# Will this change to a Trainium2 kernel pass its check?

The kernel runs 3 model parts in a row (bertl, mixerl, mpt1b) on the 8 cores of one Trainium2 chip. It is written with Tile and Bass and kept as a source tree under src/, which a build step joins into one file. The check builds it, runs it in the instruction-level simulator with the race detector on, and compares the outputs with a reference. The source before the change passes.

## The change

~~~diff
--- a/src/common/mlp.py
+++ b/src/common/mlp.py
@@ -28,17 +28,21 @@
     out = hid[:, m].rearrange("p g t -> p (g t)").rearrange("p (j r q) -> p r j q", r=8, q=q)
     b = cols[:, col + m : col + m + 1] if cols is not None else 0.0
     return s.act.mark(k.nc.scalar.activation(out=out, in_=bank.rearrange("p (r j q) -> p r j q", r=8, q=q), func=ACT.Gelu_apprx_tanh, bias=b))
-def ups(k, w, x, hid, cols, col, pairs):
-    a = k.a
+def ups(k, w, x, hid, cols, col, pair):
     n = 8 * x.shape[3]
+    per = 512 // n
+    pair = k.a.pairs[pair]
     with Section(k, "ups") as s:
-        for m in range(hid.shape[1]):
-            pair = a.pairs[pairs[m // 2]]
-            full = s.pe.mark(_sum(k, pair[:, m % 2, :n], w, [x], m, 0, x.shape[2]))
-            e = _gelu(k, pair[:, m % 2, :n], full, hid, m, cols, col, 16)
-            s.ends(e, pair) if m % 2 else None
+        for first in range(0, hid.shape[1], per):
+            ms = range(first, min(first + per, hid.shape[1]))
+            parts = [pair[:, first // per, i * n : i * n + n] for i in range(len(ms))]
+            for m, part in zip(ms, parts):
+                mm = _sum(k, part, w, [x], m, 0, x.shape[2])
+            full = s.pe.mark(mm)
+            for m, part in zip(ms, parts):
+                e = _gelu(k, part, full, hid, m, cols, col, 16)
         s.ends(full, w, x)
-        s.ends(e, hid, cols)
+        s.ends(e, pair, hid, cols)
 def up(k, w, x, hid, m, cols, col, wm=None, begun=None, q=16):
     a = k.a
     xs = x if isinstance(x, list) else [x]
--- a/src/schedule.py
+++ b/src/schedule.py
@@ -89,7 +89,7 @@
             down(k, "wd", f"hidA{c}", at, f"part{j}", drips)
             send_part(k, link, f"rp{j}", f"part{j}", early if j < 4 else None)
         for c in range(2):
-            mlp.ups(k, a["wu"], a[f"allxA{c}"], a[f"hidA{c}"], a["cols0"], bertl.COL["b_up"], (2 * c, 2 * c + 1))
+            mlp.ups(k, a["wu"], a[f"allxA{c}"], a[f"hidA{c}"], a["cols0"], bertl.COL["b_up"], c)
             k.stream.drip(1)
         part(0, 1)
         outproj.project_b(k)
@@ -108,7 +108,7 @@
         units(3, range(4))
         secondnorm.add_kept(k)
         part(5)
-        for tiles, drips in (([0, 1, 2, 3], 0), ([4], 0), ([5], 5)):
+        for tiles, drips in (([0, 1, 2, 3], 0), ([4], 0), ([5], 7)):
             secondnorm.add_up(k, "A", tiles)
             k.stream.drip(drips)
         secondnorm.second_norm(k, "A")
@@ -119,7 +119,7 @@
         for i in range(2):
             for m in range(4):
                 up(k, "wu", f"allxB{i}", f"hidB{i}", m, "bertl")
-        down(k, "wd", "hidB0", 0, "part6", drips=1)
+        down(k, "wd", "hidB0", 0, "part6")
         gain.fold(k, "cwu", "cols1", mixerl.COL["g_c0"], mixerl.COL["b_c0"], mixerl.COL["b_c0up"], 0)
         tokenmix.mix(k)
         link.scatter(a["ot"][:], a["o2"][:], "R (S q) j c -> S (j q) (R c)", hold=True, S=8, q=16)
@@ -130,9 +130,7 @@
         behind = link.group(4)
         down(k, "wd", "hidB0", 1, "part7")
         channelnorm.norm(k)
-        k.stream.drip(4)
-        for j in (6, 7):
-            send_part(k, link, f"rp{j}", f"part{j}", behind)
+        k.stream.drip(3)
         down(k, "wd", "hidB1", 0, "part8")
         warm(k, 4, 0)
         channelnorm.flip(k)
@@ -141,8 +139,6 @@
         channelnorm.keep(k)
         down(k, "wd", "hidB1", 1, "part9")
         warm(k, 4, 0)
-        for j in (8, 9):
-            send_part(k, link, f"rp{j}", f"part{j}", behind)
         early = link.group(3)
         folds = iter(range(16))
         def unit(name, n_folds, drips=0):
@@ -165,6 +161,8 @@
             unit((2, m), 1)
         for j in range(1, 4):
             unit(j, 1)
+        for j in range(6, 10):
+            send_part(k, link, f"rp{j}", f"part{j}", behind)
         finish.add_kept(k)
         unit((3, 0), 0)
         finish.add_first(k)
~~~

## Review

The diff moves the sends of parts 6 to 9 later in src/schedule.py, changes three drip counts and regroups the banks in mlp.ups. This read of src/schedule.py: where is send_part defined?

~~~text
$ cat -n src/schedule.py | sed -n '1,80p'
1	from concourse.mybir import EngineType
2	from src.bertl import config as bertl
3	from src.bertl import loads as bertl_loads
4	from src.bertl import outproj, residual, secondnorm
5	from src.bertl import plan as bertl_plan
6	from src.bertl.attention import group_a, group_b
7	from src.common import consts, gain, layout, mlp, plan, rows, stream
8	from src.common.arena import Arena, plan_of
9	from src.common.ctx import Ctx
10	from src.common.exchange import Link
11	from src.common import output
12	from src.common.section import Sems
13	from src.common.warm import warm
14	from src.mixerl import channelnorm, finish, tokenmix, tokennorm
15	from src.mixerl import config as mixerl
16	from src.mixerl import loads as mixerl_loads
17	from src.mixerl import plan as mixerl_plan
18	from src.mpt1b import config as mpt1b
19	from src.mpt1b import finish as mpt1b_finish
20	from src.mpt1b import fold, norm
21	from src.mpt1b import loads as mpt1b_loads
22	from src.mpt1b import plan as mpt1b_plan
23	def run(tc, ins, outs):
24	    k = Ctx(tc, ins, outs)
25	    k.a = Arena(tc.nc, plan_of([plan.PLAN, bertl_plan.PLAN, mixerl_plan.PLAN, mpt1b_plan.PLAN]))
26	    k.sems, k.stream = Sems(tc), stream.Stream(k)
27	    k.every = output.buffers(k)
28	    with tc.manual_schedule():
29	        tc.nc.scalar.preload_act_table_set("natural_log_exp_and_others")
30	        bertl_loads.head(k)
31	        rows.table(k, 4)
32	        consts.matrices(k)
33	        bertl_loads.value_bias(k)
34	        consts.other_heads(k)
35	        mixerl_loads.rows(k)
36	        bertl_loads.rest(k)
37	        bertl_loads.vectors(k, "vecs1", mixerl.VECS)
38	        mixerl_loads.weights(k)
39	        rows.broadcast(k, *("r_" + n for n, _ in (*bertl_loads.ROWS, *mixerl_loads.ROWS)))
40	        bertl_loads.own_rows(k)
41	        mixerl_loads.later(k)
42	        for part in ((0, 1), (0, 0), (1, 0), (1, 1)):
43	            mpt1b_loads.up(k, *part)
44	        mpt1b_loads.down(k)
45	        first_link(k)
46	        second_link(k)
47	        third_link(k)
48	        fourth_link(k)
49	def up(k, w, x, hid, m, layer, drips=0):
50	    cols, col = ("cols0", bertl.COL["b_up"]) if layer == "bertl" else ("cols1", mixerl.COL["b_c0up"])
51	    mlp.up(k, k.a[w], k.a[x], k.a[hid], m, k.a[cols], col)
52	    k.stream.drip(drips)
53	def down(k, w, hid, j, part, drips=0):
54	    mlp.down(k, k.a[w], k.a[hid], j, k.a[part])
55	    k.stream.drip(drips)
56	def send_part(k, link, dst, src, group=None):
57	    link.scatter(k.a[dst][:], k.a[src][:], "R (S q) n -> S (R q) n", group=group, S=8)
58	def rows_out(k, link, i, first, last, src):
59	    output.gather_rows(link, k.every[i][128 * first : 128 * last, :], src)
60	def store_tiles(k, i, first, last):
61	    out, src = (t[128 * first : 128 * last, :].rearrange("(a e) c -> e a c", e=16) for t in (k.outs[i], k.every[i]))
62	    output.store(k, out, src)
63	def first_link(k):
64	    a = k.a
65	    with Link(k, "attention", 5, [a[n][:] for n in ("recvA", "recvB", *(f"allxA{c}" for c in range(3)))]) as link:
66	        group_a(k)
67	        k.pid = k.nc.sync.partition_id()
68	        k.pid_both = k.nc.partition_id([EngineType.SP, EngineType.Activation])
69	        link.scatter(a["recvA"][:], a["mixA"][:], "R p S t -> S p R t")
70	        k.stream.drip(10)
71	        residual.start_a(k)
72	        group_b(k)
73	        for c in range(3):
74	            link.gather(a[f"allxA{c}"][:], a[f"x1TA{c}"][:], "R p k t -> S p R k t")
75	        link.scatter(a["recvB"][:], a["mixB"][:], "R p S t -> S p R t")
76	        k.nc.scalar.preload_act_table_set("gelu_apprx_tanh_and_others")
77	        residual.biases(k)
78	        residual.keep(k, "A")
79	def second_link(k):
80	    a = k.a
~~~

Lines 1-78 gave send_part (line 56), a link.scatter with a group, and the import of Link from src.common.exchange; they did not show the hunks. This read of the following lines asks where the old send places stand and where the drips fall.

~~~text
$ cat -n src/schedule.py | sed -n '79,158p'
79	def second_link(k):
80	    a = k.a
81	    outs = [a[n][:] for n in ("allxA3", "allxB0", "allxB1", *(f"rp{j}" for j in range(6)), "ht", "ot")]
82	    with Link(k, "tokens", 10, [*outs, k.every[0][0:768, :]]) as link:
83	        def units(c, ms, drips=0):
84	            for m in ms:
85	                up(k, "wu", f"allxA{c}", f"hidA{c}", m, "bertl", drips)
86	        early = link.group(4)
87	        def part(j, drips=0):
88	            c, at = layout.chunk(j, bertl.CHUNKS)
89	            down(k, "wd", f"hidA{c}", at, f"part{j}", drips)
90	            send_part(k, link, f"rp{j}", f"part{j}", early if j < 4 else None)
91	        for c in range(2):
92	            mlp.ups(k, a["wu"], a[f"allxA{c}"], a[f"hidA{c}"], a["cols0"], bertl.COL["b_up"], (2 * c, 2 * c + 1))
93	            k.stream.drip(1)
94	        part(0, 1)
95	        outproj.project_b(k)
96	        k.stream.drip(2)
97	        part(1, 1)
98	        units(2, (0, 1), 1)
99	        outproj.flip_b(k)
100	        for name in ("A3", "B0", "B1"):
101	            link.gather(a["allx" + name][:], a["x1T" + name][:], "R p k t -> S p R k t")
102	        consts.columns(k, "vecs1", "cols1", 6)
103	        consts.selectors(k)
104	        residual.keep(k, "B")
105	        units(2, (2, 3))
106	        for j in range(2, 5):
107	            part(j)
108	        units(3, range(4))
109	        secondnorm.add_kept(k)
110	        part(5)
111	        for tiles, drips in (([0, 1, 2, 3], 0), ([4], 0), ([5], 5)):
112	            secondnorm.add_up(k, "A", tiles)
113	            k.stream.drip(drips)
114	        secondnorm.second_norm(k, "A")
115	        tokennorm.norm(k)
116	        link.scatter(a["ht"][:], a["h"][:], "R (j q) (S c) -> S (R q) j c", hold=True, S=8, q=16)
117	        for j in (0, 3):
118	            rows_out(k, link, 0, j, j + 3, a["y0A"][16 * j : 16 * j + 48])
119	        for i in range(2):
120	            for m in range(4):
121	                up(k, "wu", f"allxB{i}", f"hidB{i}", m, "bertl")
122	        down(k, "wd", "hidB0", 0, "part6", drips=1)
123	        gain.fold(k, "cwu", "cols1", mixerl.COL["g_c0"], mixerl.COL["b_c0"], mixerl.COL["b_c0up"], 0)
124	        tokenmix.mix(k)
125	        link.scatter(a["ot"][:], a["o2"][:], "R (S q) j c -> S (j q) (R c)", hold=True, S=8, q=16)
126	def third_link(k):
127	    a = k.a
128	    outs = (*(f"alln{c}" for c in range(4)), *(f"mrp{j}" for j in range(6)), *(f"rp{j}" for j in range(6, 10)), "palln0", "palln1")
129	    with Link(k, "channels", 11, [*(a[n][:] for n in outs), k.every[1][0:512, :]]) as link:
130	        behind = link.group(4)
131	        down(k, "wd", "hidB0", 1, "part7")
132	        channelnorm.norm(k)
133	        k.stream.drip(4)
134	        for j in (6, 7):
135	            send_part(k, link, f"rp{j}", f"part{j}", behind)
136	        down(k, "wd", "hidB1", 0, "part8")
137	        warm(k, 4, 0)
138	        channelnorm.flip(k)
139	        for c in range(4):
140	            link.gather(a[f"alln{c}"][:], a[f"n1T{c}"][:], "R p k t -> S p R k t")
141	        channelnorm.keep(k)
142	        down(k, "wd", "hidB1", 1, "part9")
143	        warm(k, 4, 0)
144	        for j in (8, 9):
145	            send_part(k, link, f"rp{j}", f"part{j}", behind)
146	        early = link.group(3)
147	        folds = iter(range(16))
148	        def unit(name, n_folds, drips=0):
149	            if isinstance(name, tuple):
150	                up(k, "cwu", f"alln{name[0]}", f"mhid{name[0]}", name[1], "mixerl", drips)
151	            else:
152	                c, at = layout.chunk(name)
153	                down(k, "cwd", f"mhid{c}", at, f"mpart{name}", drips)
154	                if name < 4:
155	                    send_part(k, link, f"mrp{name}", f"mpart{name}", early if name < 3 else None)
156	            for _ in range(n_folds):
157	                fold.fold(k, next(folds))
158	        for m in range(4):
~~~

The lines up to 78 ended in first_link, which drips 10 at line 70. This read of the tail of src/schedule.py, which holds the last hunk of the diff, asks what follows unit((2, m), 1) and who reads the rp tiles after the sends.

~~~text
$ cat -n src/schedule.py | sed -n '159,238p'
159	            unit((0, m), 1)
160	        unit((1, 0), 1)
161	        unit(0, 1)
162	        for m in range(1, 4):
163	            unit((1, m), 1)
164	        for m in range(4):
165	            unit((2, m), 1)
166	        for j in range(1, 4):
167	            unit(j, 1)
168	        finish.add_kept(k)
169	        unit((3, 0), 0)
170	        finish.add_first(k)
171	        finish.finish_first(k, lambda *sums: norm.norm(k, *sums))
172	        k.stream.drip(2)
173	        for m in range(1, 4):
174	            unit((3, m), 0)
175	        norm.flip(k)
176	        for h in range(2):
177	            link.gather(a[f"palln{h}"][:], a[f"pnT{h}"][:], "R p k t -> S p R k t")
178	        rows_out(k, link, 1, 0, 4, a["y1"][0:64])
179	        last = link.group(2)
180	        for j in (4, 5):
181	            unit(j, 0)
182	            send_part(k, link, f"mrp{j}", f"mpart{j}", last)
183	        k.stream.drip(6)
184	        for j in range(0, 6, 2):
185	            store_tiles(k, 0, j, j + 2)
186	        mpt1b_finish.odd_rows(k)
187	        secondnorm.add_up(k, "B", [6, 7, 8, 9])
188	        secondnorm.second_norm(k, "B")
189	def fourth_link(k):
190	    a = k.a
191	    assert not k.stream.waiting
192	    copies = ((i, j, j + 1) for i, j in (*((1, j) for j in range(4)), *((0, j) for j in range(6, 10)), (1, 4), (1, 5)))
193	    outs = [f"prp{i}" for i in range(len(mpt1b.PIECES))] + ["all_y2" + name for name, _, _ in mpt1b.PARTS]
194	    with Link(k, "mpt", 16, [*(a[n][:] for n in outs), k.every[0][768:1280, :], k.every[1][512:768, :]]) as link:
195	        rows_out(k, link, 0, 6, 10, a["y0B"][:])
196	        halves = [a[f"palln{h}"] for h in range(2)]
197	        started = [mlp.begin(k, a.pieces("pwu00", 4), halves, m) for m in range(2)]
198	        for m in range(8):
199	            mlp.up(k, a.pieces(f"pwu{m // 4}0", 4), halves, a["phid"], m, None, 0, wm=m % 4, begun=started[m] if m < 2 else None, q=mpt1b.Q)
200	            store_tiles(k, *next(copies))
201	        for i, (g, n, c0, _) in enumerate(mpt1b.PIECES):
202	            if i == 2:
203	                finish.finish_last(k)
204	                rows_out(k, link, 1, 4, 6, a["y1"][64:96])
205	            if i in (3, 4):
206	                store_tiles(k, *next(copies))
207	            mlp.down(k, a.pieces(f"pwd{n}", 4), a["phid"], g, a[f"ppart{i}"], c0)
208	            group = link.group(1 + (n == 0)) if n != 1 else group
209	            link.scatter(a[f"prp{i}"][:], a[f"ppart{i}"][:], "R (S x) n -> S (R x) n", group=group, S=8)
210	            for j in mpt1b.SUMS.get(i, ()):
211	                finish_piece(k, link, j)
212	def finish_piece(k, link, i):
213	    g, n, c0, w = mpt1b.PIECES[i]
214	    name, pieces, first = mpt1b.part(i)
215	    mpt1b_finish.finish(k, name, pieces, first)
216	    w, c0 = w * len(pieces), 512 * (n - len(pieces) + 1) + c0
217	    gathered = k.a["all_y2" + name][:]
218	    link.gather(gathered, k.a["y2" + name][16 * first : 16 * first + w // 8], "R (b x) c -> S (R x) (b c)", x=16)
219	    output.store(k, k.outs[2][128 * g : 128 * g + 128, c0 : c0 + w], gathered, act=i in (5, 7))
~~~

The sends of part6 to part9 stood at lines 134-145 and now follow the mrp sends of lines 166-167, before add_kept at 168; secondnorm.add_up at 187 covers tiles 6 to 9. The drip counts also change at lines 111, 122 and 133. What does stream.drip issue? Line 12 of the schedule names src.common.section; the stream class is opened here from line 7.

~~~text
$ cat -n src/common/stream.py | sed -n '1,75p'
1	RING = 8
2	class Stream:
3	    def __init__(self, k):
4	        self.k, self.n, self.waiting = k, 0, []
5	        self.ring, self.turn_of_ring = [k.tc.alloc_semaphore(f"load_{i}") for i in range(RING)], 0
6	        self.softs = 0
7	        self.gate_sem, self.gates = k.tc.alloc_semaphore("gate"), 0
8	    def _next(self, n=1):
9	        at = self.turn_of_ring
10	        self.turn_of_ring += n
11	        return [(at + i) % RING for i in range(n)]
12	    def _soft(self):
13	        self.softs += 1
14	        return self.k.tc.alloc_semaphore(f"load_soft{self.softs}")
15	    def _section(self, done):
16	        self.n += 1
17	        return self.k.tc.tile_critical(name=f"load{self.n}", done=done)
18	    def load(self, tensor, parts, queue=None):
19	        sem = self._soft() if queue is self.k.nc.gpsimd else self.ring[self._next()[0]]
20	        with self._section({(sem, 16 * len(parts)): [tensor[:]]}):
21	            for out, src in parts:
22	                (queue or self.k.nc.sync).dma_start(out=out, in_=src).then_inc(sem, 16)
23	    def indirect(self, tensors, start):
24	        sem = self._soft()
25	        with self._section({(sem, 16): [t[:] for t in tensors]}):
26	            start().then_inc(sem, 16)
27	    def rows(self, pairs):
28	        sem = self.ring[self._next()[0]]
29	        with self._section({(sem, 16 * len(pairs)): [t[:] for t, _ in pairs]}):
30	            for tensor, src in pairs:
31	                self.k.nc.sync.dma_start(out=tensor[0:1, :], in_=src[:].unsqueeze(0)).then_inc(sem, 16)
32	    def _pieces(self, tensor, src):
33	        kt, m = tensor.shape[1], tensor.shape[2]
34	        rows = src[:, :].rearrange("(k p) m -> p k m", p=128)
35	        step = max(1, 1024 // m)
36	        return [(tensor, tensor[:, i : i + step, :], rows[:, i : i + step, :]) for i in range(0, kt, step)]
37	    def _load(self, pieces, gate=False):
38	        k, sems, counts, done = self.k, self.ring, [0] * RING, {}
39	        with self._section(done):
40	            if gate:
41	                self._gate()
42	            for r, (tensor, out, src) in zip(self._next(len(pieces)), pieces):
43	                if counts[r]:
44	                    k.nc.sync.wait_ge(sems[r], counts[r])
45	                k.nc.sync.dma_start(out=out, in_=src).then_inc(sems[r], 16)
46	                counts[r] += 16
47	                done.setdefault((sems[r], counts[r]), []).append(tensor[:])
48	    def weight(self, tensor, src, when=None):
49	        (when or self.now)(self._pieces(tensor, src))
50	    def _gate(self):
51	        self.gates += 1
52	        self.k.nc.tensor.nop().then_inc(self.gate_sem, 1)
53	        self.k.nc.sync.wait_ge(self.gate_sem, self.gates)
54	    def turn(self):
55	        with self._section({}):
56	            self._gate()
57	    def now(self, pieces):
58	        self._load(list(pieces))
59	    def later(self, pieces):
60	        self.waiting += pieces
61	    def drip(self, n=1):
62	        if n and self.waiting:
63	            self._load(self.waiting[:n], True)
64	            del self.waiting[:n]
~~~

Lines 63-69, 82 and 129 of the schedule open the first three links with a name, a count and receive tiles, and group(4) is made at lines 86 and 130. This read of the Link class named in line 10 asks how a group counts its members and which semaphores it uses.

~~~text
$ cat -n src/common/exchange.py | sed -n '1,80p'
1	from src.common import layout
2	class Link:
3	    def __init__(self, k, name, sends, outs):
4	        self.k, self.name, self.n = k, name, 0
5	        self.guard = k.tc.collective(replica_groups=layout.GROUPS, shared_outs=outs, sems=sends)
6	    def __enter__(self):
7	        self.cc = self.guard.__enter__()
8	        self.k.link = self
9	        return self
10	    def __exit__(self, *exc):
11	        assert exc[0] or self.n == len(self.cc.sems), (self.name, self.n)
12	        return self.guard.__exit__(*exc)
13	    def group(self, n):
14	        self.n += 1
15	        return Group(self.cc.sems[self.n - 1], n)
16	    def _send(self, out, in_, hold, group, **word):
17	        group = group or self.group(1)
18	        inc = self.cc.remote_dma_broadcast_einops(out, in_, remote_sem=group.sem, **word)
19	        if group.add(inc, [out]) and hold is not None:
20	            self.cc.wait_inc(group.sem, group.total, acquire=group.outs, block_collective=hold)
21	        return group
22	    def landed(self, group):
23	        self.cc.wait_inc(group.sem, group.total, acquire=group.outs, block_collective=True)
24	    def scatter(self, out, in_, pattern, hold=False, group=None, **sizes):
25	        return self._send(out, in_, hold, group, rearrange=pattern, sizes=sizes or None)
26	    def gather(self, out, in_, pattern, hold=False, group=None, **sizes):
27	        return self._send(out, in_, hold, group, repeat=pattern, sizes=sizes or None)
28	class Group:
29	    def __init__(self, sem, n):
30	        self.sem, self.left, self.total, self.outs = sem, n, 0, []
31	    def add(self, inc, outs):
32	        self.left -= 1
33	        self.total += inc
34	        self.outs += outs
35	        return self.left == 0
~~~

The diff moves sends from part6 to part9 and shifts drips and banks; the schedule lines show the names of the tiles but not their memory. This grep over src asks where the part, rp, hid and pair tiles are declared and placed, and where the stream is fed.

~~~text
$ grep -rnE 'part\{|"part|rp\{|"rp|hidB|hidA|pairs|stream\.(add|put|later|feed|push)|stream\.waiting|allxB|allxA' src
src/mpt1b/norm.py:17:            bank = a.pairs[2][:, half, :256]
src/mpt1b/norm.py:28:            s.ends(e, a.pairs[2])
src/mpt1b/plan.py:21:    PLAN[f"prp{_i}"] = (100864 + _at, (128, _w), BF, 5, 5)
src/mpt1b/plan.py:22:    PLAN[f"ppart{_i}"] = (109056 + _at, (128, _w), BF, 5, 5)
src/mpt1b/finish.py:15:        bank, prps = a.bank(i)[:, :128], [a[f"prp{j}"] for j in pieces]
src/mpt1b/finish.py:25:        s.ends(e, a["odd"], a.pairs[i // 2])
src/mpt1b/loads.py:8:    k.stream.later(_up(k, h, i))
src/mpt1b/loads.py:11:        k.stream.later(_block(k, f"pwd{i}", k.ins["mpt1b_w_down"], 0, 512 * i))
src/bertl/secondnorm.py:13:                mm = nc.tensor.matmul(a.pairs[SUMS][:rows, n, :], lhsT=pick[:80, :rows], rhs=kept(k, g)[:, n * 512 : (n + 1) * 512], start=g == "A", stop=False)
src/bertl/secondnorm.py:14:        s.ends(s.pe.mark(mm), a.pairs[SUMS], a["ident"], a["sel5"], *(a[ROWS[g][1]] for g in "AB"))
src/bertl/secondnorm.py:20:            bank = a.pairs[SUMS][:rows, n, :]
src/bertl/secondnorm.py:22:                rhs = a[f"rp{j}"][:, n * 512 : (n + 1) * 512]
src/bertl/secondnorm.py:25:        s.ends(m, a.pairs[SUMS], a["sel"], *(a[f"rp{j}"] for j in js))
src/bertl/secondnorm.py:30:    x, t, ln, y0 = a.pairs[SUMS][:rows], a[sn][:rows], a[f"ln{2 + i}"], a["y0" + g]
src/bertl/secondnorm.py:40:            s.ends(m, a.pairs[SUMS])
src/bertl/secondnorm.py:46:        s.ends(m, a.pairs[SUMS]) if g == "A" else None
src/bertl/probs.py:24:            mm = nc.tensor.matmul(a.pairs[i][:, h, cols], lhsT=a[f"k{h}"][:, 128 * key : 128 * key + 128], rhs=a[f"q{h}"][:, queries], start=True, stop=True)
src/bertl/probs.py:27:    e = s.act.mark(nc.scalar.activation(out=a[f"p{slot}"][:, :, :w], in_=a.pairs[i][:, :, :w], func=ACT.Exp, scale=0.125))
src/bertl/plan.py:4:    "part": (4384, (128, 10, 2, 2), F32, 0, 1),
src/bertl/plan.py:42:    PLAN[f"allxA{_i}"] = (88576 + 2048 * _a, (128, 8, 8, 16 * (_b - _a)), BF, 0, 2)
src/bertl/plan.py:43:    PLAN[f"hidA{_i}"] = (203264 + 1024 * _a, (128, 4, _b - _a, 128), BF, 2, 2)
src/bertl/plan.py:46:    PLAN[f"allxB{_i}"] = (100864 + 4096 * _i, (128, 8, 8, 32), BF, 0, 3)
src/bertl/plan.py:47:    PLAN[f"hidB{_i}"] = (38912 + 2048 * _i, (128, 4, 2, 128), BF, 3, 3)
src/bertl/plan.py:56:    PLAN[f"part{_j}"] = (109056 + 2048 * _j, (128, 1024), BF, 2, 3)
src/bertl/plan.py:57:    PLAN[f"rp{_j}"] = (121344 + 2048 * _j, (128, 1024), BF, 1, 3)
src/bertl/plan.py:59:    PLAN[f"part{6 + _j}"] = (43008 + 2048 * _j, (128, 1024), BF, 3, 4)
src/bertl/plan.py:60:    PLAN[f"rp{6 + _j}"] = (100864 + 2048 * _j, (128, 1024), BF, 4, 4)
src/bertl/outproj.py:11:        bank = a.pairs[pair][:rows, n, :]
src/bertl/outproj.py:22:    x, marks = [a.pairs[pair][:rows, n, :] for n in range(2)], []
src/bertl/outproj.py:36:    s.ends(last if g == "A" else m, a.pairs[pair])
src/bertl/outproj.py:48:            s.ends(m, a.pairs[pair])
src/bertl/attention.py:49:    k.max_pairs, k.turn_banks = (0, 2), (2, 3)
src/bertl/attention.py:87:                s.ends(mark, a.pairs[bank // 2])
src/bertl/scores.py:8:        c = k.max_pairs[0]
src/bertl/scores.py:9:        k.max_pairs = (*k.max_pairs[1:], c)
src/bertl/scores.py:10:        pair = a.pairs[c]
src/bertl/scores.py:21:            out, src = a["part"][:, 5 * b + i0 + i, :, 0], pair[:]
src/bertl/scores.py:23:            out, src = a["part"][:, tiles, :, 1].rearrange("p t h -> p h t"), pair[:, :, : n * 128].rearrange("p h (t r) -> p h t r", t=n)
src/bertl/scores.py:29:    s.dve.wait(s.dve.mark(nc.vector.tensor_reduce(out=neg, in_=a["part"][:, tiles], axis=AX.X, op=ALU.max, negate=True)))
src/bertl/scores.py:32:    s.ends(low, *(a[name] for name in ("nm", "part", "neg")))
(98 lines in all)
~~~

drip takes the first n waiting pieces and puts a wait on the sync queue for the tensor engine (stream.py 50-64). A group waits on one semaphore after its last member (exchange.py 16-20). The grep places part6 to part9 from 43008 and rp6 to rp9 from 100864 (bertl/plan.py 56-60). Which tiles lie in those bytes and with what last two plan numbers?

~~~text
$ cat -n src/bertl/plan.py | sed -n '1,66p'
1	from src.bertl.config import CHUNKS
2	from src.common.ctx import BF, F32
3	PLAN = {
4	    "part": (4384, (128, 10, 2, 2), F32, 0, 1),
5	    "bv": (4544, (128, 128), BF, 0, 0),
6	    "neg": (4800, (128, 10, 2), F32, 0, 0),
7	    "wo": (34816, (128, 8, 1024), BF, 0, 2),
8	    "wu": (51200, (128, 8, 512), BF, 0, 3),
9	    "wd": (59392, (128, 4, 1024), BF, 0, 3),
10	    "recvA": (86016, (128, 8, 80), BF, 0, 1),
11	    "recvB": (87296, (128, 8, 80), BF, 0, 2),
12	    "y0B": (86016, (64, 1024), BF, 4, 5),
13	    "xT0": (129536, (128, 8, 640), BF, 0, 0),
14	    "xT1": (139776, (128, 8, 640), BF, 0, 0),
15	    "s": (133632, (128, 1024), F32, 1, 3),
16	    "t": (137728, (128, 1024), F32, 1, 3),
17	    "s2": (141824, (128, 1024), F32, 1, 4),
18	    "t2": (170496, (128, 1024), F32, 2, 4),
19	    "wq": (150016, (128, 8, 128), BF, 0, 0),
20	    "wk": (152064, (128, 8, 128), BF, 0, 0),
21	    "wv": (154112, (128, 8, 128), BF, 0, 0),
22	    "q0": (156160, (128, 1280), BF, 0, 1),
23	    "q1": (158720, (128, 1280), BF, 0, 1),
24	    "k0": (161280, (128, 1280), BF, 0, 1),
25	    "k1": (163840, (128, 1280), BF, 0, 1),
26	    "v": (168960, (128, 10, 256), BF, 0, 1),
27	    "nm": (174080, (128, 10, 128), BF, 0, 1),
28	    "mixA": (176640, (128, 8, 80), BF, 0, 1),
29	    "mixB": (177920, (128, 8, 80), BF, 0, 1),
30	    "xbB": (187904, (80, 1024), F32, 0, 2),
31	    "xoA": (202240, (80, 1024), BF, 0, 1),
32	    "xoB": (204288, (80, 1024), BF, 0, 1),
33	    "nrmB": (192000, (80, 1024), BF, 1, 2),
34	    "nrmA": (196096, (80, 1024), BF, 1, 2),
35	    "r_bab": (198144, (96, 1024), F32, 0, 2),
36	    "y0A": (209408, (96, 1024), BF, 2, 4),
37	}
38	for _i, _n in enumerate(("bo", "ga", "ba", "gm", "bm", "bd")):
39	    PLAN["r_" + _n] = (67584 + 2048 * _i, (96, 1024), BF, 0, 4 if _n in ("gm", "bm") else 2)
40	for _i, (_a, _b) in enumerate(CHUNKS):
41	    PLAN[f"x1TA{_i}"] = (206336 + 256 * _a, (128, 8, 16 * (_b - _a)), BF, 1, 1) if _a < 5 else (178176, (128, 8, 16), BF, 2, 2)
42	    PLAN[f"allxA{_i}"] = (88576 + 2048 * _a, (128, 8, 8, 16 * (_b - _a)), BF, 0, 2)
43	    PLAN[f"hidA{_i}"] = (203264 + 1024 * _a, (128, 4, _b - _a, 128), BF, 2, 2)
44	for _i in range(2):
45	    PLAN[f"x1TB{_i}"] = (202240 + 512 * _i, (128, 8, 32), BF, 2, 2)
46	    PLAN[f"allxB{_i}"] = (100864 + 4096 * _i, (128, 8, 8, 32), BF, 0, 3)
47	    PLAN[f"hidB{_i}"] = (38912 + 2048 * _i, (128, 4, 2, 128), BF, 3, 3)
48	for _i in range(4):
49	    PLAN[f"p{_i}"] = (109056 + 2048 * _i, (128, 2, 512), BF, 1, 1)
50	for _i, _n in enumerate(("ls", "rec")):
51	    PLAN[_n] = (117248 + 2048 * _i, (128, 512), F32, 1, 1)
52	    PLAN[_n + "1"] = (166400 + 1024 * _i, (128, 256), F32, 1, 1)
53	for _j in range(10):
54	    PLAN[f"x{_j}"] = (109056 + 2048 * _j, (128, 1024), BF, 0, 0)
55	for _j in range(6):
56	    PLAN[f"part{_j}"] = (109056 + 2048 * _j, (128, 1024), BF, 2, 3)
57	    PLAN[f"rp{_j}"] = (121344 + 2048 * _j, (128, 1024), BF, 1, 3)
58	for _j in range(4):
59	    PLAN[f"part{6 + _j}"] = (43008 + 2048 * _j, (128, 1024), BF, 3, 4)
60	    PLAN[f"rp{6 + _j}"] = (100864 + 2048 * _j, (128, 1024), BF, 4, 4)
~~~

The grep result also named src/mpt1b/plan.py lines 21-22, where prp and ppart share base offsets 100864 and 109056 with earlier tiles. This read asks which streamed mpt1b weights lie over part6 to part9, at 43008 upward, and from which plan number.

~~~text
$ cat -n src/mpt1b/plan.py | sed -n '1,50p'
1	from src.common.ctx import BF, F32
2	from src.mpt1b.config import PARTS, PIECES
3	PLAN = {
4	    "odd": (6144, (128, 2, 128), BF, 4, 5),
5	    "fold0": (137728, (128, 512), F32, 4, 4),
6	    "fold1": (139776, (128, 512), F32, 4, 4),
7	    "phid": (96768, (128, 8, 2, 128), BF, 5, 5),
8	    "pn": (117248, (96, 1024), BF, 5, 5),
9	}
10	for _n, _at, _first in (("00", 145920, 1), ("01", 179200, 1), ("10", 154112, 2), ("11", 162304, 2)):
11	    for _i in range(4):
12	        PLAN[f"pwu{_n}.{_i}"] = (_at + 2048 * _i, (128, 2, 512), BF, _first, 5)
13	for _i, (_at, _first) in enumerate(((187904, 4), (198144, 3), (51200, 4), (59392, 4))):
14	    for _j in range(4):
15	        PLAN[f"pwd{_i}.{_j}"] = (_at + 2048 * _j, (128, 2, 512), BF, _first, 5)
16	for _i in range(2):
17	    PLAN[f"palln{_i}"] = (127488 + 2048 * _i, (128, 8, 4, 32), BF, 4, 5)
18	    PLAN[f"pnT{_i}"] = (119296 + 256 * _i, (128, 4, 32), BF, 5, 5)
19	for _i, (_, _, _c0, _w) in enumerate(PIECES):
20	    _at = 1024 * (_i - (_c0 > 0)) + 2 * _c0
21	    PLAN[f"prp{_i}"] = (100864 + _at, (128, _w), BF, 5, 5)
22	    PLAN[f"ppart{_i}"] = (109056 + _at, (128, _w), BF, 5, 5)
23	_at = 10240
24	for _j, (_n, _pieces, _) in enumerate(PARTS):
25	    _w = sum(PIECES[_i][3] for _i in _pieces)
26	    PLAN["all_y2" + _n] = (_at, (128, _w), BF, 5, 5)
27	    PLAN["y2" + _n] = (67584 + 256 * _j, (128, 128), BF, 5, 5)
28	    _at += 2 * _w
~~~

The grep named src/mpt1b/loads.py lines 8 and 11 as feeders of stream.later. The schedule calls them at lines 42-44 in the order (0,1), (0,0), (1,0), (1,1). This read asks how many pieces each call queues, so that the piece taken by each drip can be counted.

~~~text
$ cat -n src/mpt1b/loads.py | sed -n '1,30p'
1	def _block(k, name, src, row, col):
2	    for i, w in enumerate(k.a.pieces(name, 4)):
3	        r = row + 256 * i
4	        yield w, w[:], src[r : r + 256, col : col + 512].rearrange("(k p) m -> p k m", p=128)
5	def _up(k, h, i):
6	    return _block(k, f"pwu{h}{i}", k.ins["mpt1b_w_up"], 1024 * i, 512 * h)
7	def up(k, h, i):
8	    k.stream.later(_up(k, h, i))
9	def down(k):
10	    for i in (1, 2, 0, 3):
11	        k.stream.later(_block(k, f"pwd{i}", k.ins["mpt1b_w_down"], 0, 512 * i))
~~~

The waiting list is filled through later, and schedule line 41 also calls mixerl_loads.later, whose pieces come ahead of the mpt1b ones. This grep asks for every call to later, weight and drip in src, and where the piece helpers sit.

~~~text
$ grep -rnE 'later|\.drip\(|\.turn\(|def ups|mlp\.ups|pieces\(|_block|weight\(' src
src/mpt1b/loads.py:1:def _block(k, name, src, row, col):
src/mpt1b/loads.py:2:    for i, w in enumerate(k.a.pieces(name, 4)):
src/mpt1b/loads.py:6:    return _block(k, f"pwu{h}{i}", k.ins["mpt1b_w_up"], 1024 * i, 512 * h)
src/mpt1b/loads.py:8:    k.stream.later(_up(k, h, i))
src/mpt1b/loads.py:11:        k.stream.later(_block(k, f"pwd{i}", k.ins["mpt1b_w_down"], 0, 512 * i))
src/bertl/loads.py:31:        stream.weight(a[n], ins["bertl_" + src])
src/schedule.py:41:        mixerl_loads.later(k)
src/schedule.py:52:    k.stream.drip(drips)
src/schedule.py:55:    k.stream.drip(drips)
src/schedule.py:70:        k.stream.drip(10)
src/schedule.py:92:            mlp.ups(k, a["wu"], a[f"allxA{c}"], a[f"hidA{c}"], a["cols0"], bertl.COL["b_up"], (2 * c, 2 * c + 1))
src/schedule.py:93:            k.stream.drip(1)
src/schedule.py:96:        k.stream.drip(2)
src/schedule.py:113:            k.stream.drip(drips)
src/schedule.py:133:        k.stream.drip(4)
src/schedule.py:172:        k.stream.drip(2)
src/schedule.py:183:        k.stream.drip(6)
src/schedule.py:197:        started = [mlp.begin(k, a.pieces("pwu00", 4), halves, m) for m in range(2)]
src/schedule.py:199:            mlp.up(k, a.pieces(f"pwu{m // 4}0", 4), halves, a["phid"], m, None, 0, wm=m % 4, begun=started[m] if m < 2 else None, q=mpt1b.Q)
src/schedule.py:207:            mlp.down(k, a.pieces(f"pwd{n}", 4), a["phid"], g, a[f"ppart{i}"], c0)
src/common/arena.py:36:    def pieces(self, name, n):
src/common/stream.py:32:    def _pieces(self, tensor, src):
src/common/stream.py:48:    def weight(self, tensor, src, when=None):
src/common/stream.py:49:        (when or self.now)(self._pieces(tensor, src))
src/common/stream.py:59:    def later(self, pieces):
src/common/mlp.py:31:def ups(k, w, x, hid, cols, col, pairs):
src/mixerl/loads.py:6:        k.stream.weight(k.a[n], k.ins["mixerl_" + src])
src/mixerl/loads.py:7:def later(k):
src/mixerl/loads.py:8:    k.stream.weight(k.a["cwd"], k.ins["mixerl_w_c0down"], k.stream.later)
~~~

Loads queue four pieces per block, and later queues cwd first; the total drips at 70-183 are 36, so with eight blocks of four cwd has likely four. Pieces 19 to 25 then fall to the drip of 7 at line 111: piece 25 is pwd2.0, at 51200 like wu (bertl/plan.py 8, mpt1b/plan.py 13), and wu is read later at lines 119-121. Does Arena order such overlapping tiles, and how?

~~~text
$ cat -n src/common/arena.py | sed -n '1,70p'
1	from src.common.ctx import BF, F32, I32
2	BASE = 16512
3	SIZE = 212800
4	BYTES = {BF: 2, F32: 4, I32: 4}
5	def plan_of(layers):
6	    plan = {}
7	    for rows in layers:
8	        for name, row in rows.items():
9	            assert name not in plan, name
10	            plan[name] = row
11	    return plan
12	def check(plan):
13	    spans = []
14	    for name, (off, shape, dt, first, last) in plan.items():
15	        size = BYTES[dt]
16	        for n in shape[1:]:
17	            size *= n
18	        assert off % 32 == 0 and off + size <= SIZE, (name, off, size)
19	        spans.append((off, off + size, first, last, name))
20	    spans.sort()
21	    for i, (lo, hi, first, last, name) in enumerate(spans):
22	        for lo2, hi2, first2, last2, name2 in spans[i + 1 :]:
23	            if lo2 >= hi:
24	                break
25	            assert last < first2 or last2 < first, f"{name} [{lo}, {hi}) and {name2} [{lo2}, {hi2}) share bytes in one phase"
26	class Arena:
27	    def __init__(self, nc, plan):
28	        check(plan)
29	        self.nc, self.plan, self.placed = nc, plan, {}
30	        self.pairs = [nc.alloc_psum_tensor(f"pair{i}", [128, 2, 512], F32) for i in range(4)]
31	    def __getitem__(self, name):
32	        if name not in self.placed:
33	            off, shape, dt, _, _ = self.plan[name]
34	            self.placed[name] = self.nc.alloc_sbuf_tensor_at(name, list(shape), dt, offset=BASE + off)
35	        return self.placed[name]
36	    def pieces(self, name, n):
37	        return [self[f"{name}.{i}"] for i in range(n)]
38	    def bank(self, i):
39	        return self.pairs[i // 2][:, i % 2, :]
~~~

Arena places each tensor raw at BASE plus its planned offset (arena.py 31-35) and its check compares plan numbers (22-25), so it does not order pwd2.0 against wu. The open question is how the library's Tile sections and the simulator treat a read through wu of bytes last written through pwd2.0: is it ordered only, or reported? This grep in the library looks for that rule.

~~~text
$ grep -rnE 'another tensor|other tensor|different tensor|[Ss]tale|last writer|last_writer|overwritten|[Bb]ad read|never written|uninitiali[sz]ed (read|mem|SBUF)|clobber' lib/concourse
(library or docs, not printed)
~~~

The grep in lib/concourse did not show the rule for a read through one tensor of bytes written through another, so the form of the report stays open. The overlap itself rests on read lines: pwd2.0 at 51200 is loaded at line 113, before the wu reads of lines 119-121.

## Verdict

1. The change regroups mlp.ups, moves the sends of part6 to part9 behind unit(3), and makes the drips 7, 0, 3 instead of 5, 1, 4.
2. Queue order (schedule.py 41-44, mpt1b/loads.py 10): cwd, pwu01, pwu00, pwu10, pwu11, pwd1, pwd2, pwd0, pwd3. Eight blocks have 4 pieces each; cwd likely has 4, since the old drips are 10+2+1+2+1+2+5+1+4+2+6 = 36 and line 191 requires an empty queue.
3. Before line 111 the drips took 10+2+1+2+1+2 = 18 pieces. The old 5 and 1 took pieces 19-24, ending with pwd1.3; pwd2 (25-28) came at line 133, in third_link.
4. The new 7 takes pieces 19-25. Piece 25 is pwd2.0, at 51200 for 2048 bytes (mpt1b/plan.py 13-15), inside wu, 51200 for 8192 bytes (bertl/plan.py 8). Lines 119-121 still read wu for hidB0 and hidB1.
5. The function check in arena.py compares plan numbers (arena.py 22-25). The gate waits for the tensor engine at the drip (stream.py 50-53), not for later readers. The load therefore precedes those reads, likely ordered by Tile; the library's rule was not read.
6. Group(4) sums its four sends on one semaphore (exchange.py 28-35), so the move keeps its count. Other users of bytes 43008-51200 during the later sends, the read of rp6 to rp9, and the bank regrouping in mlp.ups remain open, weighed lower.
7. The heaviest risk fires: wu is read where its bytes are pwd2.0's. Bad read fits; wrong values is the alternative.

Forecast: bad read.

## The check

~~~text
tile_stack_bertl_mixerl_mpt1b.py: 41 modules, 1621 lines
E   concourse.bass_interp.WorkerFailure: Worker process crashed during simulation: 1 (exit code 1), 2 (exit code 1), 3 (exit code 1), 4 (exit code 1), 5 (exit code 1), 6 (exit code 1), 7 (exit code 1), 8 (exit code 1)
E   Worker 1 raised RuntimeError: Attempt to read data for sbuf tensor timed_kernel/wu_277 (id: 42) accessed memory that's potentially conflicting with
E     - timed_kernel/pwd2.0_407 (debug: Some(OpDebugInfo(OpDebugInfoData { op_name: None, tensorizer_id: None, filename: Some("tile_stack_bertl_mixerl_mpt1b.py"), lineno: Some(641), bass_funcname: Some("common_arena__Arena.__getitem__"), kernel_name: Some("test_tile_stack_bertl_mixerl_mpt1b:timed_kernel"), 
E    [len(self.mem_ids) = 235]
E   caused by RuntimeError: in instruction I-1909: OpDebugInfo(OpDebugInfoData { op_name: None, tensorizer_id: None, filename: Some("tile_stack_bertl_mixerl_mpt1b.py"), lineno: Some(935), bass_funcname: Some("common_mlp___sum"), kernel_name: Some("test_tile_stack_bertl_mixerl_mpt1b:timed_kernel"), 
E   (The other workers' errors are in this exception's `raised`, and on stderr.)
1 failed
~~~

## Finding the cause

The check names a read of wu, in _sum of mlp, that conflicts with pwd2.0: the seventh piece of line 111. It does not show which wu read met it, nor settle the hazards left open. This grep for CHUNKS and def chunk asks which code uses chunk sizes in the new bank grouping.

~~~text
$ grep -rnE 'CHUNKS|def chunk' src
src/bertl/config.py:5:CHUNKS = ((0, 1), (1, 3), (3, 5), (5, 6))
src/bertl/probs.py:4:CHUNKS = (
src/bertl/probs.py:10:    for b, t0, n in CHUNKS[c][0]:
src/bertl/probs.py:15:    return 128 * sum(n for _, _, n in CHUNKS[c][0])
src/bertl/probs.py:22:        s.pe.wait(*(k.row_ready[5 * b + t0 + t][h] for b, t0, n in CHUNKS[c][0] for t in range(n)))
src/bertl/probs.py:32:    places, parts = CHUNKS[c][3], list(_parts(c, r))
src/bertl/probs.py:44:    return [lambda a, b=b, at=at: a.bank(b)[:, at : at + w] for b, at in CHUNKS[c][3]], *(x + "1" * (w < 512) for x in ("ls", "rec")), w
src/bertl/probs.py:47:    parts, group, m0, places = CHUNKS[c]
src/bertl/plan.py:1:from src.bertl.config import CHUNKS
src/bertl/plan.py:40:for _i, (_a, _b) in enumerate(CHUNKS):
src/bertl/outproj.py:1:from src.bertl.config import CHUNKS, EPS, GROUPS, ROWS
src/bertl/outproj.py:41:    outs = [(slice(Q * i, Q * j), a[f"x1TA{c}"]) for c, (i, j) in enumerate(CHUNKS[:3])]
src/schedule.py:88:            c, at = layout.chunk(j, bertl.CHUNKS)
src/common/layout.py:5:CHUNKS = ((0, 1), (1, 2), (2, 4), (4, 6))
src/common/layout.py:6:def chunk(j, chunks=CHUNKS):
src/mixerl/channelnorm.py:4:from src.common.layout import CHUNKS, Q
src/mixerl/channelnorm.py:29:    parts = [(slice(Q * first, Q * last), a[f"n1T{i}"][:]) for i, (first, last) in enumerate(CHUNKS)]
src/mixerl/channelnorm.py:32:        for i in range(len(CHUNKS)):
src/mixerl/plan.py:2:from src.common.layout import CHUNKS
src/mixerl/plan.py:21:for _i, (_a, _b) in enumerate(CHUNKS):
~~~

The two plans already read put pwd pieces, wu and part6 to part9 in known bytes; the mixerl plan imported at schedule line 17 has not been shown. Does any mixerl tile share 43008-51200 or 100864-109056 while the moved sends are still pending, and how large is cwd?

~~~text
$ cat -n src/mixerl/plan.py | sed -n '1,60p'
1	from src.common.ctx import BF, F32
2	from src.common.layout import CHUNKS
3	PLAN = {
4	    "wtu": (6144, (128, 6, 512), BF, 0, 3),
5	    "wtd": (12288, (128, 4, 768), BF, 0, 3),
6	    "cwu": (18432, (128, 8, 512), BF, 0, 4),
7	    "cwd": (26624, (128, 4, 1024), BF, 0, 4),
8	    "r_gt": (79872, (96, 1024), BF, 0, 4),
9	    "r_bt": (81920, (96, 1024), BF, 0, 4),
10	    "r_bcd": (83968, (96, 1024), BF, 0, 4),
11	    "ht": (4544, (128, 6, 128), BF, 1, 3),
12	    "ot": (194048, (96, 1024), BF, 1, 3),
13	    "x1m": (174592, (96, 1024), F32, 3, 4),
14	    "h": (187904, (96, 1024), BF, 3, 3),
15	    "h1": (189952, (128, 4, 128), BF, 3, 3),
16	    "o2": (190976, (128, 6, 128), BF, 3, 3),
17	    "n1": (196096, (96, 1024), BF, 3, 3),
18	    "y1": (196096, (96, 1024), BF, 4, 5),
19	    "kept": (34816, (64, 2, 1024), BF, 4, 4),
20	}
21	for _i, (_a, _b) in enumerate(CHUNKS):
22	    PLAN[f"n1T{_i}"] = (206848 + 256 * _a, (128, 8, 16 * (_b - _a)), BF, 3, 4)
23	    PLAN[f"alln{_i}"] = (88576 + 2048 * _a, (128, 8, 8, 16 * (_b - _a)), BF, 3, 4)
24	    PLAN[f"mhid{_i}"] = (109056 + 1024 * _a, (128, 4, _b - _a, 128), BF, 4, 4)
25	for _j, _at in enumerate((67584, 69632, 71680, 77824, 133632, 135680)):
26	    PLAN[f"mpart{_j}"] = (115200 + 2048 * _j, (128, 1024), BF, 4, 4)
27	    PLAN[f"mrp{_j}"] = (_at, (128, 1024), BF, 4, 4)
~~~

The same error arises in _sum of src/common/mlp.py, whose start and stop flags were not read. This read asks how _sum writes a bank part and what ups does with several parts in one bank.

~~~text
$ cat -n src/common/mlp.py | sed -n '1,75p'
1	from src.common.ctx import ACT
2	from src.common.section import Section
3	def _pair(k):
4	    k.unit = (k.unit + 1) % 2
5	    return k.unit
6	def _tile(w, f, cols):
7	    if not isinstance(w, list):
8	        return w[:, f, cols]
9	    n = w[0].shape[1]
10	    return w[f // n][:, f % n, cols]
11	def _all(*ws):
12	    return [t for w in ws for t in (w if isinstance(w, list) else [w])]
13	def _sum(k, bank, w, xs, wm, first, n):
14	    kt = xs[0].shape[2]
15	    for f in range(first, first + n):
16	        rhs = xs[f // kt][:, :, f % kt, :]
17	        mm = k.nc.tensor.matmul(bank, lhsT=_tile(w, f, slice(wm * 128, wm * 128 + 128)), rhs=rhs, start=f == 0, stop=f == kt * len(xs) - 1)
18	    return mm
19	def begin(k, w, xs, wm):
20	    a, x, i = k.a, xs[0], _pair(k)
21	    with Section(k, "up_begin") as s:
22	        m = s.pe.mark(_sum(k, a.pairs[i][:, 0, : 8 * x.shape[3]], w, xs, wm, 0, x.shape[2]))
23	        s.ends(m, *_all(w)[: x.shape[2] // w[0].shape[1]], x, a.pairs[i])
24	    return i
25	def _gelu(k, bank, full, hid, m, cols, col, q):
26	    s = k.s
27	    s.act.wait(full)
28	    out = hid[:, m].rearrange("p g t -> p (g t)").rearrange("p (j r q) -> p r j q", r=8, q=q)
29	    b = cols[:, col + m : col + m + 1] if cols is not None else 0.0
30	    return s.act.mark(k.nc.scalar.activation(out=out, in_=bank.rearrange("p (r j q) -> p r j q", r=8, q=q), func=ACT.Gelu_apprx_tanh, bias=b))
31	def ups(k, w, x, hid, cols, col, pair):
32	    n = 8 * x.shape[3]
33	    per = 512 // n
34	    pair = k.a.pairs[pair]
35	    with Section(k, "ups") as s:
36	        for first in range(0, hid.shape[1], per):
37	            ms = range(first, min(first + per, hid.shape[1]))
38	            parts = [pair[:, first // per, i * n : i * n + n] for i in range(len(ms))]
39	            for m, part in zip(ms, parts):
40	                mm = _sum(k, part, w, [x], m, 0, x.shape[2])
41	            full = s.pe.mark(mm)
42	            for m, part in zip(ms, parts):
43	                e = _gelu(k, part, full, hid, m, cols, col, 16)
44	        s.ends(full, w, x)
45	        s.ends(e, pair, hid, cols)
46	def up(k, w, x, hid, m, cols, col, wm=None, begun=None, q=16):
47	    a = k.a
48	    xs = x if isinstance(x, list) else [x]
49	    i = _pair(k) if begun is None else begun
50	    wm = m if wm is None else wm
51	    kt, n = xs[0].shape[2], 8 * xs[0].shape[3]
52	    with Section(k, "up") as s:
53	        bank, first = a.pairs[i][:, 0, :n], 0 if begun is None else kt
54	        full = s.pe.mark(_sum(k, bank, w, xs, wm, first, kt * len(xs) - first))
55	        e = _gelu(k, bank, full, hid, m, cols, col, q)
56	        s.ends(full, *_all(w)[first // w[0].shape[1] if first else 0 :], *xs[begun is not None :])
57	        s.ends(e, a.pairs[i], hid, *([cols] if cols is not None else []))
58	def down(k, w, hid, j, part, first=0):
59	    nc, a = k.nc, k.a
60	    i = _pair(k)
61	    kt = hid.shape[1]
62	    with Section(k, "down") as s:
63	        for n in range((part.shape[1] + 511) // 512):
64	            cols = slice(n * 512, min(n * 512 + 512, part.shape[1]))
65	            bank = a.pairs[i][:, n, : cols.stop - cols.start]
66	            for f in range(kt):
67	                mm = nc.tensor.matmul(bank, lhsT=hid[:, f, j, :], rhs=_tile(w, f, slice(first + cols.start, first + cols.stop)), start=f == 0, stop=f == kt - 1)
68	            full = s.pe.mark(mm)
69	            s.act.wait(full)
70	            s.ends(s.act.mark(nc.scalar.copy(out=part[:, cols], in_=bank)), a.pairs[i], part)
71	        s.ends(full, *_all(w), hid)
~~~

No mixerl tile shares bytes 43008-51200 (mixerl/plan.py 4-27), and cwd has shape 4 by 1024, so it queues 4 pieces (stream.py 32-36). In ups, four parts of 128 or two of 256 columns fill one bank (mlp.py 32-38; bertl/config.py 5). Does a drip of 6 at line 111 with 4 at line 133 remove the conflict on wu, and does anything else fail?

The message names a read of wu in _sum (mlp.py 17) that finds bytes of pwd2.0. Before line 111 of src/schedule.py the drips take 10+2+1+2+1+2 = 18 pieces: cwd 4, pwu01 4, pwu00 4, pwu10 4, pwu11 2. The change raised the drip after secondnorm.add_up of tile 5 from 5 to 7, so it takes pwu11.2, pwu11.3, pwd1.0 to pwd1.3 and also pwd2.0. That piece lies at 51200 (mpt1b/plan.py 13), the start of wu (bertl/plan.py 8). The up calls of lines 119-121 for hidB0 and hidB1 read wu after that load. The old counts kept pwd2 for third_link, after those calls. Six pieces is the most that line 111 can take; the seventh belongs to the drip in third_link.

~~~diff
--- a/src/schedule.py
+++ b/src/schedule.py
@@ -108,7 +108,7 @@
         units(3, range(4))
         secondnorm.add_kept(k)
         part(5)
-        for tiles, drips in (([0, 1, 2, 3], 0), ([4], 0), ([5], 7)):
+        for tiles, drips in (([0, 1, 2, 3], 0), ([4], 0), ([5], 6)):
             secondnorm.add_up(k, "A", tiles)
             k.stream.drip(drips)
         secondnorm.second_norm(k, "A")
@@ -130,7 +130,7 @@
         behind = link.group(4)
         down(k, "wd", "hidB0", 1, "part7")
         channelnorm.norm(k)
-        k.stream.drip(3)
+        k.stream.drip(4)
         down(k, "wd", "hidB1", 0, "part8")
         warm(k, 4, 0)
         channelnorm.flip(k)
~~~

The conflict on wu should be gone, as pwd2.0 to pwd2.3 load in third_link after the last wu read. The total of 36 pieces keeps the queue empty at line 191. The moved sends and the regrouped banks likely hold, and the check likely passes.

~~~text
tile_stack_bertl_mixerl_mpt1b.py: 41 modules, 1621 lines
Relative error of output 0 in the simulator: 3.483e-03
Relative error of output 1 in the simulator: 5.167e-03
Relative error of output 2 in the simulator: 5.878e-03
1 passed
~~~

The fix was run again with one part left out at a time (lines of the changed kernel):
- src/schedule.py:111: needed; without it: E   concourse.bass_interp.WorkerFailure: Worker process crashed during simulation: 1 (exit code 1), 2 (exit code 1), 3 (exit code 1), 4 (exit code 1), 5 (exit code 1), 6 (exit code 1), 7 (exit code 1)
- src/schedule.py:133: needed; without it: E   AssertionError

## Why

The change raised the count that line 111 of src/schedule.py gives the drip at line 113 from 5 to 7. With 18 pieces already taken, the seventh was piece 25, pwd2.0, placed at 51200, the first bytes of wu (src/mpt1b/plan.py:13, src/bertl/plan.py:8). The up calls at lines 119-121 read wu afterwards, and the run stopped in _sum at a read of wu conflicting with pwd2.0. With 6 at line 111 and 4 at line 133 the check passed, the moved sends and regrouped banks left in place. Without the part at line 111 workers crashed again; without the one at line 133 an AssertionError came. The kernel failed with pwd2.0 loaded before the wu reads of lines 119-121, and passed with pwd2.0 loaded after them and all drips together taking 36 pieces.

Read before the verdict: src/schedule.py:1-80, src/schedule.py:79-158, src/schedule.py:159-238, src/common/stream.py:1-75, src/common/exchange.py:1-80, src/bertl/plan.py:1-66, src/mpt1b/plan.py:1-50, src/mpt1b/loads.py:1-30, src/common/arena.py:1-70.
